# Will this change to a Trainium2 kernel pass its check?

The kernel runs 3 model parts in a row (qformer, siglip, santa) on the 8 cores of one Trainium2 chip. It is written with Tile and Bass and kept as a source tree under src/, which a build step joins into one file. The check builds it, runs it in the instruction-level simulator with the race detector on, and compares the outputs with a reference. The source before the change passes.

## The change

~~~diff
--- a/src/common/norm.py
+++ b/src/common/norm.py
@@ -46,12 +46,12 @@
         fill.pop(0)(s)
     pe.wait(a)
     a = pe.did(chain(nc, var, [(ones[:], sq[:, j, :]) for j in [*range(own), *range(twice)]]))
-    if fill:
-        fill.pop(0)(s)
     act.wait(a)
     a = act.did(nc.scalar.activation(rstd, var, ACT.Ln, scale=1.0 / (128 * n), bias=k.consts.eps(eps)))
     act.wait(a)
     a = act.did(nc.scalar.activation(rstd, rstd, ACT.Exp, scale=-0.5))
+    if fill:
+        fill.pop(0)(s)
     dve.wait(a, g)
     return out, dve.did(nc.vector.tensor_tensor(out, out, over(rstd, n), ALU.mult))
 
--- a/src/common/setup.py
+++ b/src/common/setup.py
@@ -17,6 +17,7 @@
         nc.vector.wait_ge(k.eye_sem, 16)
         s.dve.did(nc.vector.tensor_copy(c.ident[:], c.id32[:]))
         c.fill(k, s)
+        k.warm.fill(k, s)
         heads.zeros(k, s, p)
         s.pool.settle()
         s.pool.did(nc.gpsimd.memset(k.stack3.raw[:], 0.0))
--- /dev/null
+++ b/src/common/warm.py
@@ -0,0 +1,11 @@
+BANK = 7
+class Warm:
+    def __init__(self, put, dtype):
+        self.source = put("warm", [128, 512], dtype)
+    def fill(self, k, s):
+        s.pool.settle()
+        return s.pool.did(k.nc.gpsimd.memset(self.source[:], 1.0))
+def warm(k, n):
+    for _ in range(n):
+        k.nc.tensor.matmul(k.arena.bank(BANK), lhsT=k.consts.ones[:], rhs=k.warm.source[:], start=True, stop=True)
+
--- a/src/qformer/layer.py
+++ b/src/qformer/layer.py
@@ -3,32 +3,38 @@
 from src.common.lines import Section
 from src.common.matmul import blocks_of, fold
 from src.common.out_proj import project
+from src.common.warm import warm
 from src.qformer import cross_attention, heads, inputs, memory, residual, self_attention
 from src.qformer.plan import CROSS, MEMORY, SELF
 ALU = mybir.AluOpType
 BLOCKS = (128, 128, 128)
 def self_half(k, p):
     with Section(k, "q_self") as s:
+        warm(k, 8)
         marks = inputs.turn_x(k, s, p)
-        a = k.stack.turn(k, s, 7)
+        a = k.stack.turn(k, s, 6)
         for line in (s.act, s.dve, s.pool):
             line.wait(a)
         b = heads.mask_bias(k, s, p, "q_b_q", 0)
         s.act.wait(b)
         marks = self_attention.project(k, s, p, marks)
-        own = lambda s: inputs.turn_own(k, s, p, 7, a)
-        fill = [lambda s: memory.turn(k, s, p, own(s))]
+        fill = [lambda s: memory.turn(k, s, p, inputs.turn_own(k, s, p, 6, a))]
         self_attention.run(k, s, p, marks, fill)
     k.x.scatter("mix0", p.mix_got[0][:], p.mix_give[:])
-def out_half(k, p, n, w, names, before=None, fill=()):
-    with Section(k, f"q_out{n}") as s:
-        if before:
-            before(s)
-        ps, a = project(k, s, w, lambda c: p.mix_got[n][:, c, :], 8, 6, 0)
-        residual.close(k, s, p, ps, a, names, fill)
-    k.x.gather(f"x{n}", p.x_all[n][:], p.x_give[:].rearrange("p j t -> p (j t)"))
+def first_out(k, p):
+    with Section(k, "q_out0") as s:
+        keys = lambda b, *tiles: memory.keys(k, s, p, b, tiles)
+        keys(0, 0, 1)
+        ps, a = project(k, s, p.w_o, lambda c: p.mix_got[0][:, c, :], 8, 6, 0)
+        marks = []
+        def rest(s):
+            memory.keys_out(k, s, p, 0, marks[-1])
+            memory.keys_out(k, s, p, 1, keys(1, 0, 1, 2, 3))
+        fill = [lambda s: keys(0, 2), lambda s: marks.append(keys(0, 3)), rest]
+        residual.close(k, s, p, ps, a, ("q_g_a", "q_b_a", None), fill)
+    k.x.gather("x0", p.x_all[0][:], p.x_give[:].rearrange("p j t -> p (j t)"))
+    k.x.scatter("k", p.kT[:], p.k_give[:])
 def values(k, p):
-    k.x.scatter("k", p.kT[:], p.k_give[:])
     with Section(k, "q_values") as s:
         a = k.stack2.turn(k, s, 5)
         s.dve.wait(a)
@@ -48,15 +54,17 @@
         marks = down(k, s, p.w_down, p.hid, marks, 6, BLOCKS, p.y_give, (3, 4, 5))
         s.hand(p.y_give, *marks)
         k.stack3.turn(k, s, 6)
+        warm(k, 12)
     k.x.scatter("y", p.y_got[:], p.y_give[:])
-def first_out(k, p):
-    fill = [lambda s: memory.keys(k, s, p, 1, (0, 1)), lambda s: memory.keys(k, s, p, 1, (2, 3))]
-    out_half(k, p, 0, p.w_o, ("q_g_a", "q_b_a", None), lambda s: memory.keys(k, s, p, 0, range(4)), fill)
-    values(k, p)
 def second_out(k, p):
-    out_half(k, p, 1, p.w_co, ("q_g_c", "q_b_c", "q_b_down"))
+    with Section(k, "q_out1") as s:
+        warm(k, 8)
+        ps, a = project(k, s, p.w_co, lambda c: p.mix_got[1][:, c, :], 8, 6, 0)
+        fill = [lambda s: warm(k, 2), lambda s: warm(k, 3), lambda s: warm(k, 14)]
+        residual.close(k, s, p, ps, a, ("q_g_c", "q_b_c", "q_b_down"), fill)
+    k.x.gather("x1", p.x_all[1][:], p.x_give[:].rearrange("p j t -> p (j t)"))
 def close(k, s, p):
     ps = k.arena.bank(0)[:, 0:192]
     a = s.pe.did(fold(k.nc, k.consts.ident, ps, p.y_got))
-    return residual.close(k, s, p, ps.rearrange("p (j t) -> p j t", t=32), a, ("q_g_m", "q_b_m", None), end=True)
+    return residual.close(k, s, p, ps.rearrange("p (j t) -> p j t", t=32), a, ("q_g_m", "q_b_m", None), [lambda s: warm(k, 2), lambda s: warm(k, 3), lambda s: warm(k, 4)], end=True)
 
--- a/src/qformer/memory.py
+++ b/src/qformer/memory.py
@@ -4,24 +4,24 @@
 def starts(c):
     return c // 2 * 192 + c % 2 * 64
 def turn(k, s, p, free):
-    for bank, (lo, hi) in zip(MEMORY, ((0, 8), (8, 11))):
-        if lo:
-            s.pe.wait(free)
-        ps, ins = turn_blocks(k, [p.mem_nat[:, 128 * j : 128 * j + 128] for j in range(lo, hi)], bank, 128)
+    for lo, hi in ((0, 8), (8, 11)):
+        s.pe.wait(free)
+        ps, ins = turn_blocks(k, [p.mem_nat[:, 128 * j : 128 * j + 128] for j in range(lo, hi)], MEMORY[0], 128)
         a = s.pe.did(ins)
         s.act.wait(a)
-        s.act.did(k.nc.scalar.copy(p.memT[:, lo:hi, :], ps))
+        free = s.act.did(k.nc.scalar.copy(p.memT[:, lo:hi, :], ps))
 def keys(k, s, p, b, tiles):
     nc, ps = k.nc, k.arena.bank(MEMORY[b])
     for t in tiles:
         at, here = starts(4 * b + t), ps[:, 128 * t : 128 * t + 128]
         chain(nc, here, [(p.w_ck[:, j, at : at + 128], p.memT[:, j, :]) for j in range(11)], stop=False)
         ins = nc.tensor.matmul(here, lhsT=p.rows[:, at : 128 + at], rhs=k.consts.ones[0:1, :], start=False, stop=True)
-    if 3 in tiles:
-        a = s.pe.did(ins)
-        s.act.wait(a)
-        a = s.act.did(nc.scalar.copy(p.k_give[:, 4 * b : 4 * b + 4, :], ps.rearrange("p (s r) -> p s r", r=128)))
-        s.hand(MEMORY[b], a)
+    return s.pe.did(ins)
+def keys_out(k, s, p, b, ready):
+    s.act.wait(ready)
+    ps = k.arena.bank(MEMORY[b])
+    a = s.act.did(k.nc.scalar.copy(p.k_give[:, 4 * b : 4 * b + 4, :], ps.rearrange("p (s r) -> p s r", r=128)))
+    s.hand(MEMORY[b], a)
 def values(k, s, p):
     nc = k.nc
     for b, bank in enumerate(MEMORY):
--- a/src/qformer/plan.py
+++ b/src/qformer/plan.py
@@ -1,8 +1,8 @@
 from src.common.arena import BF, F32
 from src.common.attend import Rings
 SELF = Rings(rows=(0, 1), shifted=(2, 3), sums=(5,), outputs=(4,))
-CROSS = Rings(rows=(0, 1), shifted=(2, 3), sums=(5, 7), outputs=(4, 6))
-MEMORY = (6, 7)
+CROSS = Rings(rows=(0, 1), shifted=(2, 3), sums=(5,), outputs=(4, 6))
+MEMORY = (6, 5)
 class Plan:
     def __init__(self, m):
         p = m.early.put
--- a/src/santa/layer.py
+++ b/src/santa/layer.py
@@ -3,7 +3,7 @@
 def turn_keys(k, p):
     with Section(k, "t_keys") as s:
         s.pool.did(k.nc.gpsimd.memset(p.q_got[:, 8:16, :], 0.0))
-        keys.turn(k, s, p, (4, 5, 6, 7))
+        keys.turn(k, s, p, (3, 4, 5, 6))
 def attention_half(k, p):
     dma = k.v_row_sem
     with Section(k, "t_new") as s:
@@ -18,7 +18,7 @@
 def out_half(k, p):
     nc, ones, ident = k.nc, k.consts.ones, k.consts.ident
     with Section(k, "t_out") as s:
-        ps = k.arena.bank(7)[0:96, 0:256]
+        ps = k.arena.bank(0)[0:96, 0:256]
         nc.tensor.matmul(ps, lhsT=ones[0:1, 0:96], rhs=p.rows[:, 128:384], start=True, stop=False)
         res = p.res_got[:].rearrange("p c (b i) -> p (c b) i", i=2)
         for i in range(2):
--- a/src/schedule.py
+++ b/src/schedule.py
@@ -7,6 +7,7 @@
 from src.common.rows_out import natural, store
 from src.common.setup import more_vectors, setup
 from src.common.stream import Stream
+from src.common.warm import Warm
 from src.common.vectors import Columns, Stack
 from src.qformer import layer as qformer
 from src.qformer import load as qformer_load
@@ -43,7 +44,7 @@
         self.stack, self.stack2, self.stack3 = Stack(put, "stack", 21), Stack(put, "stack2", 40), Stack(put, "stack3", 100)
         columns = Columns(self.stack, self.stack2, self.stack3)
         self.col, self.wide = columns.col, columns.wide
-        self.stream = Stream(self)
+        self.stream, self.warm = Stream(self), Warm(put, BF)
         self.y0_all = self.nc.dram_tensor("y0_all", [256, 768], BF)
         self.y1_all = self.nc.dram_tensor("y1_all", [256, 1152], BF)
 def between(k, p, s):
@@ -75,6 +76,7 @@
         st.after(p.mix_got[0])
         qformer_load.cross(k, p, st, pid)
         qformer.first_out(k, p)
+        qformer.values(k, p)
         st.after(p.x_all[0])
         qformer_load.late(k, p, st)
         siglip_load.vectors(k, k.stack3)
--- a/src/siglip/attention.py
+++ b/src/siglip/attention.py
@@ -9,7 +9,7 @@
 def project(k, s, p):
     nc, pe = k.nc, s.pe
     marks = []
-    for i, bank in enumerate((4, 5, 6, 7)):
+    for i, bank in enumerate((4, 5, 6, 3)):
         ps = k.arena.bank(bank)[0:108, 0:256]
         a = pe.did(chain(nc, ps, [(p.w_qkv[:, j, i, :], blocks_of(p.x_all[0], 32, j)) for j in range(9)]))
         bias = k.col(f"s_pack{i}", parts=108)
--- a/src/siglip/layer.py
+++ b/src/siglip/layer.py
@@ -3,6 +3,7 @@
 from src.common.lines import Section
 from src.common.matmul import blocks_of, fold
 from src.common.out_proj import project
+from src.common.warm import warm
 from src.siglip import attention as heads
 from src.siglip import residual
 from src.siglip.config import FF_BLOCKS
@@ -13,6 +14,7 @@
 def attention(k, p):
     with Section(k, "s_attention") as s:
         heads.run(k, s, p)
+        warm(k, 10)
     k.x.scatter("s_mix", p.mix_got[:], p.mix_give[:])
 def out(k, p):
     with Section(k, "s_out") as s:
@@ -27,6 +29,7 @@
         marks = up(k, s, p.w_up, lambda j: blocks_of(p.x_all[1], 32, j), 9, FF_BLOCKS, lambda m: bias(k, m), p.hid, (0, 1, 2))
         marks = down(k, s, p.w_down, p.hid, marks, 9, FF_BLOCKS, p.y_give, (3, 4, 5, 6))
         s.hand(p.y_give, *marks)
+        warm(k, 12)
     k.x.scatter("s_y", p.y_got[:], p.y_give[:])
 def close(k, s, p):
     ps = k.arena.bank(0)[:, 0:288]
--- a/src/siglip/plan.py
+++ b/src/siglip/plan.py
@@ -1,6 +1,6 @@
 from src.common.arena import BF, F32
 from src.common.attend import Rings
-ATTEND = Rings(rows=(0, 1), shifted=(2, 3), sums=(5,), outputs=(6, 7))
+ATTEND = Rings(rows=(0, 1), shifted=(2, 3), sums=(5,), outputs=(6, 4))
 class Plan:
     def __init__(self, m):
         p = m.siglip.put
--- a/src/siglip/residual.py
+++ b/src/siglip/residual.py
@@ -1,5 +1,6 @@
 from concourse import mybir
 from src.common.norm import layer_norm, total
+from src.common.warm import warm
 ALU = mybir.AluOpType
 def enter(k, s, p, y0T, ready):
     nc, wide = k.nc, k.wide
@@ -11,7 +12,7 @@
         s.dve.did(nc.vector.tensor_tensor(p.xb[:, lo:hi, :], y0T[:, 0 : hi - lo, :], wide("s_b_o", 32, lo, hi), ALU.add))
 def middle(k, s, p, ps, ready):
     nc, wide = k.nc, k.wide
-    out, a = layer_norm(k, s, total(k, ps, p.xb, p.r), [ready], 9, 0, 32, 1e-6, lambda lo, hi: wide("s_g_m", 32, lo, hi), 1)
+    out, a = layer_norm(k, s, total(k, ps, p.xb, p.r), [ready], 9, 0, 32, 1e-6, lambda lo, hi: wide("s_g_m", 32, lo, hi), 1, [lambda s: warm(k, 2), lambda s: warm(k, 3), lambda s: warm(k, 14)])
     s.dve.wait(a)
     a = s.dve.did(nc.vector.tensor_tensor(p.x_give[:], out, wide("s_b_m", 32), ALU.add))
     s.hand(p.x_give, a)
~~~

## Review

The change moves PSUM banks, adds warm matmuls into bank 7 and splits the memory keys. How do Section, the line waits, settle and hand in src/common/lines.py order one section after another?

~~~text
$ cat -n src/common/lines.py | sed -n '1,43p'
1	import re
2	class Line:
3	    def __init__(self, engine, sem):
4	        self.engine, self.sem, self.n = engine, sem, 0
5	    def did(self, ins):
6	        ins.then_inc(self.sem, 1)
7	        self.n += 1
8	        return self, self.n
9	    def wait(self, *marks):
10	        for line, n in marks:
11	            self.engine.wait_ge(line.sem, n)
12	    def settle(self):
13	        if self.n:
14	            self.engine.wait_ge(self.sem, self.n)
15	class Section:
16	    def __init__(self, k, name):
17	        self.k, self.name, self.done, self.handed = k, name, {}, set()
18	        nc = k.nc
19	        self.pe, self.act = Line(nc.tensor, k.sems["pe"]), Line(nc.scalar, k.sems["act"])
20	        self.dve, self.pool = Line(nc.vector, k.sems["dve"]), Line(nc.gpsimd, k.sems["pool"])
21	        self.lines = self.pe, self.act, self.dve, self.pool
22	    def hand(self, tensor, *marks):
23	        tensor = self.k.arena.psum[tensor] if isinstance(tensor, int) else tensor
24	        for line, n in marks:
25	            self.done.setdefault((line.sem, n), []).append(tensor[:])
26	        self.handed.add(tensor.name)
27	    def counted(self, sem, total, *tensors):
28	        self.done[(sem, total)] = [t[:] for t in tensors]
29	        self.handed |= {t.name for t in tensors}
30	    def __enter__(self):
31	        self.guard = self.k.tc.tile_critical(name=self.name, done=self.done)
32	        self.guard.__enter__()
33	        return self
34	    def __exit__(self, kind, value, trace):
35	        if kind is None:
36	            body = " ".join(map(str, self.k.nc.cur_bb.bb.instructions))
37	            named = dict.fromkeys(re.findall(r"sym_ap\(([^)]*)\)", body))
38	            tensors = self.k.arena.tensors
39	            rest = [tensors[n][:] for n in named if n in tensors and n not in self.handed]
40	            for line in self.lines:
41	                if line.n:
42	                    self.done.setdefault((line.sem, line.n), []).extend(rest)
43	        return self.guard.__exit__(kind, value, trace)
~~~

Lines 36 to 42 of lines.py name as done, at each counted line's last value, the tiles of a section that were not handed; handed tiles stand at their own marks (lines 22 to 26); a matmul without did raises no count. Which banks does src/qformer/layer.py use before the change?

~~~text
$ cat -n src/qformer/layer.py | sed -n '1,61p'
1	from concourse import mybir
2	from src.common.ffn import down, up
3	from src.common.lines import Section
4	from src.common.matmul import blocks_of, fold
5	from src.common.out_proj import project
6	from src.qformer import cross_attention, heads, inputs, memory, residual, self_attention
7	from src.qformer.plan import CROSS, MEMORY, SELF
8	ALU = mybir.AluOpType
9	BLOCKS = (128, 128, 128)
10	def self_half(k, p):
11	    with Section(k, "q_self") as s:
12	        marks = inputs.turn_x(k, s, p)
13	        a = k.stack.turn(k, s, 7)
14	        for line in (s.act, s.dve, s.pool):
15	            line.wait(a)
16	        b = heads.mask_bias(k, s, p, "q_b_q", 0)
17	        s.act.wait(b)
18	        marks = self_attention.project(k, s, p, marks)
19	        own = lambda s: inputs.turn_own(k, s, p, 7, a)
20	        fill = [lambda s: memory.turn(k, s, p, own(s))]
21	        self_attention.run(k, s, p, marks, fill)
22	    k.x.scatter("mix0", p.mix_got[0][:], p.mix_give[:])
23	def out_half(k, p, n, w, names, before=None, fill=()):
24	    with Section(k, f"q_out{n}") as s:
25	        if before:
26	            before(s)
27	        ps, a = project(k, s, w, lambda c: p.mix_got[n][:, c, :], 8, 6, 0)
28	        residual.close(k, s, p, ps, a, names, fill)
29	    k.x.gather(f"x{n}", p.x_all[n][:], p.x_give[:].rearrange("p j t -> p (j t)"))
30	def values(k, p):
31	    k.x.scatter("k", p.kT[:], p.k_give[:])
32	    with Section(k, "q_values") as s:
33	        a = k.stack2.turn(k, s, 5)
34	        s.dve.wait(a)
35	        s.dve.did(k.nc.vector.tensor_tensor(p.xb[:], p.xb[:], k.wide("q_b_co", 32), ALU.add))
36	        s.pool.wait(a)
37	        heads.mask_bias(k, s, p, "q_b_cq", 1)
38	        memory.values(k, s, p)
39	    k.x.scatter("v", p.v[:], p.v_give[:])
40	def cross_half(k, p):
41	    with Section(k, "q_cross") as s:
42	        cross_attention.run(k, s, p)
43	    k.x.scatter("mix1", p.mix_got[1][:], p.mix_give[:])
44	def ffn(k, p, beside):
45	    with Section(k, "q_ffn") as s:
46	        beside(s)
47	        marks = up(k, s, p.w_up, lambda j: blocks_of(p.x_all[1], 32, j), 6, BLOCKS, lambda m: k.col("q_b_up", m), p.hid, (0, 1, 2))
48	        marks = down(k, s, p.w_down, p.hid, marks, 6, BLOCKS, p.y_give, (3, 4, 5))
49	        s.hand(p.y_give, *marks)
50	        k.stack3.turn(k, s, 6)
51	    k.x.scatter("y", p.y_got[:], p.y_give[:])
52	def first_out(k, p):
53	    fill = [lambda s: memory.keys(k, s, p, 1, (0, 1)), lambda s: memory.keys(k, s, p, 1, (2, 3))]
54	    out_half(k, p, 0, p.w_o, ("q_g_a", "q_b_a", None), lambda s: memory.keys(k, s, p, 0, range(4)), fill)
55	    values(k, p)
56	def second_out(k, p):
57	    out_half(k, p, 1, p.w_co, ("q_g_c", "q_b_c", "q_b_down"))
58	def close(k, s, p):
59	    ps = k.arena.bank(0)[:, 0:192]
60	    a = s.pe.did(fold(k.nc, k.consts.ident, ps, p.y_got))
61	    return residual.close(k, s, p, ps.rearrange("p (j t) -> p j t", t=32), a, ("q_g_m", "q_b_m", None), end=True)
~~~

Line 33 turns stack2 through bank 5 in the section in which line 38 calls memory.values, and the change makes MEMORY (6, 5). In src/qformer/memory.py, does values wait before its matmuls write the second bank?

~~~text
$ cat -n src/qformer/memory.py | sed -n '1,35p'
1	from src.common.matmul import chain
2	from src.common.turn import turn_blocks
3	from src.qformer.plan import MEMORY
4	def starts(c):
5	    return c // 2 * 192 + c % 2 * 64
6	def turn(k, s, p, free):
7	    for bank, (lo, hi) in zip(MEMORY, ((0, 8), (8, 11))):
8	        if lo:
9	            s.pe.wait(free)
10	        ps, ins = turn_blocks(k, [p.mem_nat[:, 128 * j : 128 * j + 128] for j in range(lo, hi)], bank, 128)
11	        a = s.pe.did(ins)
12	        s.act.wait(a)
13	        s.act.did(k.nc.scalar.copy(p.memT[:, lo:hi, :], ps))
14	def keys(k, s, p, b, tiles):
15	    nc, ps = k.nc, k.arena.bank(MEMORY[b])
16	    for t in tiles:
17	        at, here = starts(4 * b + t), ps[:, 128 * t : 128 * t + 128]
18	        chain(nc, here, [(p.w_ck[:, j, at : at + 128], p.memT[:, j, :]) for j in range(11)], stop=False)
19	        ins = nc.tensor.matmul(here, lhsT=p.rows[:, at : 128 + at], rhs=k.consts.ones[0:1, :], start=False, stop=True)
20	    if 3 in tiles:
21	        a = s.pe.did(ins)
22	        s.act.wait(a)
23	        a = s.act.did(nc.scalar.copy(p.k_give[:, 4 * b : 4 * b + 4, :], ps.rearrange("p (s r) -> p s r", r=128)))
24	        s.hand(MEMORY[b], a)
25	def values(k, s, p):
26	    nc = k.nc
27	    for b, bank in enumerate(MEMORY):
28	        ps = k.arena.bank(bank)[:, 0:384]
29	        chain(nc, ps, [(p.memT[:, j, :], p.w_cv[:, j, 384 * b : 384 * b + 384]) for j in range(11)], stop=False)
30	        a = s.pe.did(nc.tensor.matmul(ps, lhsT=k.consts.ones[0:1, :], rhs=p.rows[:, 768 + 384 * b : 1152 + 384 * b], start=False, stop=True))
31	        give = p.v_give[:].rearrange("p (j e) c -> p j e c", e=2)
32	        line, copy = (s.dve, nc.vector.tensor_copy) if b else (s.act, nc.scalar.copy)
33	        line.wait(a)
34	        for e in range(2):
35	            line.did(copy(give[:, 2 * b : 2 * b + 2, e, :], ps.rearrange("p (j c) -> p j c", c=192)[:, :, 64 * e : 64 * e + 128]))
~~~

memory.py lines 28 to 30 would write bank 5 from PE with no wait. How does src/common/vectors.py turn a stack through its bank, which engine drains the bank, and which mark does it return?

~~~text
$ cat -n src/common/vectors.py | sed -n '1,31p'
1	from src.common.arena import BF, F32
2	from src.common.lines import Section
3	class Stack:
4	    def __init__(self, put, name, rows, dtype=BF):
5	        self.rows, self.used, self.at, self.parts = rows, 0, {}, []
6	        self.raw = put(name + "_raw", [rows, 128], dtype)
7	        self.cols = put(name + "_cols", [128, rows], F32)
8	    def add(self, name, src, rows, width=128, start=0, same_rows=False):
9	        if not same_rows:
10	            self.at[name] = (self.used, rows)
11	            self.used += rows
12	        r0 = self.at[name][0]
13	        assert self.used <= self.rows, name
14	        self.parts.append((self.raw[r0 : r0 + rows, start : start + width], src.rearrange("(r w) -> r w", w=width)))
15	    def turn(self, k, s, bank):
16	        ps = k.arena.bank(bank, BF)[:, 0 : self.rows]
17	        a = s.pe.did(k.nc.tensor.transpose(ps, self.raw[:], k.consts.ident[0 : self.rows, 0 : self.rows]))
18	        s.dve.wait(a)
19	        return s.dve.did(k.nc.vector.tensor_copy(self.cols[:], ps))
20	class Columns:
21	    def __init__(self, *stacks):
22	        self.stacks = stacks
23	    def find(self, name):
24	        return next((st.cols, *st.at[name]) for st in self.stacks if name in st.at)
25	    def col(self, name, i=0, parts=128, start=0):
26	        cols, c, _ = self.find(name)
27	        return cols[start : start + parts, c + i : c + i + 1]
28	    def wide(self, name, width, lo=0, hi=None):
29	        cols, c, rows = self.find(name)
30	        hi = rows if hi is None else hi
31	        return cols[:, c + lo : c + hi].unsqueeze(2).broadcast_to([128, hi - lo, width])
~~~

DVE reads bank 5 at vectors.py line 19, and memory.values would write it from PE with no wait. Does mask_bias in src/qformer/heads.py put a PE wait on DVE between them?

~~~text
$ cat -n src/qformer/heads.py | sed -n '1,33p'
1	from concourse import mybir
2	ALU = mybir.AluOpType
3	ACT = mybir.ActivationFunctionType
4	def queries(k, s, p, ps, ready, name, which):
5	    nc, act, dve, col, m = k.nc, s.act, s.dve, k.col, k.col("mask")
6	    low, up = slice(0, 64), slice(64, 128)
7	    dve.wait(ready)
8	    a = dve.did(nc.vector.tensor_scalar(p.qz[low, 0, :], ps[low, 0:128], col(name, parts=64), None, ALU.add))
9	    act.wait(ready)
10	    b = act.did(nc.scalar.activation(p.qz[up, 1, :], ps[up, 128:256], ACT.Identity, bias=col(name, parts=64, start=64)))
11	    c = dve.did(nc.vector.tensor_scalar(p.qz[low, 2, :], ps[low, 128:256], col(name, parts=64), m[low, :], ALU.add, ALU.mult))
12	    bias = p.masked_bias[up, which : which + 1]
13	    d = act.did(nc.scalar.activation(p.qz[up, 2, :], ps[up, 0:128], ACT.Identity, bias=bias, scale=m[up, :]))
14	    return [a], [b], [c, d]
15	def zeros(k, s, p):
16	    for rows, u in ((slice(64, 128), 0), (slice(0, 64), 1)):
17	        s.pool.settle()
18	        s.pool.did(k.nc.gpsimd.memset(p.qz[rows, u, :], 0.0))
19	def mask_bias(k, s, p, name, which):
20	    s.pool.settle()
21	    return s.pool.did(k.nc.gpsimd.tensor_tensor(p.masked_bias[:, which : which + 1], k.col(name), k.col("mask"), ALU.mult))
22	def finish(k, s, p):
23	    nc, dve, m = k.nc, s.dve, k.col("mask")
24	    g = p.mix_give[:].rearrange("p s t -> p (s t)")
25	    def run(u, o, r, marks):
26	        dve.wait(*marks)
27	        if u < 2:
28	            rows = slice(64 * u, 64 * u + 64)
29	            return dve.did(nc.vector.tensor_tensor(g[rows, 128 * u : 128 * u + 128], o[rows, :], r[rows, :], ALU.mult))
30	        for rows, cols in ((slice(0, 64), slice(128, 256)), (slice(64, 128), slice(0, 128))):
31	            a = dve.did(nc.vector.scalar_tensor_tensor(g[rows, cols], o[rows, :], m[rows, :], r[rows, :], ALU.mult, ALU.mult))
32	        return a
33	    return run
~~~

Lines 19 to 21 of heads.py call settle on the Pool line and do one product; no PE wait is there. Does chain in src/common/matmul.py contain a wait that orders the second write of bank 5 after the DVE copy?

~~~text
$ cat -n src/common/matmul.py | sed -n '1,9p'
1	def chain(nc, out, pairs, start=True, stop=True):
2	    last = len(pairs) - 1
3	    for i, (lhsT, rhs) in enumerate(pairs):
4	        ins = nc.tensor.matmul(out, lhsT=lhsT, rhs=rhs, start=start and i == 0, stop=stop and i == last)
5	    return ins
6	def blocks_of(x_all, width, j):
7	    return x_all[:].rearrange("p c (j t) -> p c j t", t=width)[:, :, j, :]
8	def fold(nc, ident, ps, got):
9	    return chain(nc, ps, [(ident[:], got[:, c, :]) for c in range(8)])
~~~

matmul.py lines 1 to 5 hold matmuls alone, so bank 5 in q_values has no PE wait. CROSS loses bank 7 from sums and ATTEND takes 4. Does src/common/attend.py wait for the earlier readers of reused ring banks?

~~~text
$ cat -n src/common/attend.py | sed -n '1,80p'
1	from concourse import mybir
2	from src.common.arena import BF, F32
3	from src.common.matmul import chain
4	ALU = mybir.AluOpType
5	ACT = mybir.ActivationFunctionType
6	class Rings:
7	    def __init__(self, rows, shifted, sums, outputs):
8	        self.rows, self.shifted, self.sums, self.outputs = rows, shifted, sums, outputs
9	    def banks(self):
10	        return [*self.rows, *self.shifted, *self.sums, *self.outputs]
11	def attend(k, s, units, tiles, values, scale, rings, scratch, finish, fill=()):
12	    nc, ones, ident = k.nc, k.consts.ones, k.consts.ident
13	    pe, act, dve = s.pe, s.act, s.dve
14	    diag, pT, maxes, recip = scratch
15	    pieces = -(-tiles // 4)
16	    each = tiles // pieces
17	    value, value_marks = values
18	    fill, read, turned, exped, freed, summed = list(fill), [], [], [], [], []
19	    def maxima(u):
20	        q, keys, ready = units[u]
21	        pe.wait(*ready)
22	        for c in range(pieces):
23	            i = u * pieces + c
24	            if i >= len(rings.rows):
25	                pe.wait(read[i - len(rings.rows)])
26	            ps = k.arena.bank(rings.rows[i % len(rings.rows)])[:, 0 : 128 * each]
27	            a = pe.did(nc.tensor.matmul(ps, lhsT=q, rhs=keys[:, 128 * each * c : 128 * each * (c + 1)], start=True, stop=True))
28	            dve.wait(a)
29	            read.append(dve.did(nc.vector.tensor_reduce(maxes[:, 2 * u + c : 2 * u + c + 1], ps, mybir.AxisListType.X, ALU.max)))
30	        top, a = maxes[:, 2 * u : 2 * u + 1], read[-1]
31	        if pieces == 2:
32	            dve.wait(a)
33	            a = dve.did(nc.vector.tensor_tensor(top, top, maxes[:, 2 * u + 1 : 2 * u + 2], ALU.max))
34	        dve.wait(a)
35	        turned.append(dve.did(nc.vector.tensor_scalar(diag[:, u, :], ident[:], top, -1.0, ALU.mult, ALU.mult)))
36	    def weights(u):
37	        q, keys, _ = units[u]
38	        pe.wait(turned[u])
39	        for c in range(pieces):
40	            i = u * pieces + c
41	            if i >= len(rings.shifted):
42	                pe.wait(exped[i - len(rings.shifted)])
43	            ps = k.arena.bank(rings.shifted[i % len(rings.shifted)])[:, 0 : 128 * each]
44	            shift = diag[:, u, :].unsqueeze(1).broadcast_to([128, each, 128])
45	            nc.tensor.matmul(ps, lhsT=ones[:], rhs=shift, start=True, stop=False)
46	            for t in range(each):
47	                at = 128 * (each * c + t)
48	                ins = nc.tensor.matmul(ps[:, 128 * t : 128 * t + 128], lhsT=keys[:, at : at + 128], rhs=q, start=False, stop=t == each - 1)
49	            a = pe.did(ins)
50	            act.wait(a)
51	            exped.append(act.did(nc.scalar.activation(pT[:, u, each * c : each * (c + 1), :], ps, ACT.Exp, scale=scale)))
52	    def weigh(u):
53	        if u >= len(rings.sums):
54	            pe.wait(summed[u - len(rings.sums)])
55	        if u >= len(rings.outputs):
56	            pe.wait(freed[u - len(rings.outputs)])
57	        total = k.arena.bank(rings.sums[u % len(rings.sums)])[:, 0:128]
58	        for c in range(pieces):
59	            pe.wait(exped[u * pieces + c])
60	            pairs = [(ones[:], pT[:, u, t, :]) for t in range(each * c, each * (c + 1))]
61	            ins = chain(nc, total, pairs, start=c == 0, stop=c == pieces - 1)
62	        a = pe.did(ins)
63	        r = recip[:, 128 * (u % 4) : 128 * (u % 4) + 128]
64	        dve.wait(a)
65	        summed.append(dve.did(nc.vector.reciprocal(r, total)))
66	        pe.wait(*value_marks)
67	        parts = value(u, 0).shape[1]
68	        o = k.arena.bank(rings.outputs[u % len(rings.outputs)])[0:parts, 0:128]
69	        a = pe.did(chain(nc, o, [(value(u, t), pT[:, u, t, :]) for t in range(tiles)]))
70	        freed.append(finish(u, o, r, (summed[u], a)))
71	    n = len(units)
72	    for step in range(n + 2):
73	        if step < n:
74	            maxima(step)
75	        if fill:
76	            fill.pop(0)(s)
77	        if 0 <= step - 1 < n:
78	            weights(step - 1)
79	        if 0 <= step - 2:
80	            weigh(step - 2)
~~~

attend.py lines 53 to 56 wait for earlier readers of sums and outputs. The change gives siglip's project bank 3, a shifted bank. What orders its readers before attend?

~~~text
$ cat -n src/siglip/attention.py | sed -n '1,45p'
1	from concourse import mybir
2	from src.common.arena import BF
3	from src.common.attend import attend
4	from src.common.matmul import blocks_of, chain
5	from src.siglip.config import SCALE
6	from src.siglip.plan import ATTEND
7	ALU = mybir.AluOpType
8	ACT = mybir.ActivationFunctionType
9	def project(k, s, p):
10	    nc, pe = k.nc, s.pe
11	    marks = []
12	    for i, bank in enumerate((4, 5, 6, 7)):
13	        ps = k.arena.bank(bank)[0:108, 0:256]
14	        a = pe.did(chain(nc, ps, [(p.w_qkv[:, j, i, :], blocks_of(p.x_all[0], 32, j)) for j in range(9)]))
15	        bias = k.col(f"s_pack{i}", parts=108)
16	        if i % 2:
17	            s.act.wait(a)
18	            marks.append(s.act.did(nc.scalar.activation(p.qk[:, i, :], ps, ACT.Identity, bias=bias)))
19	        else:
20	            s.dve.wait(a)
21	            marks.append(s.dve.did(nc.vector.tensor_scalar(p.qk[:, i, :], ps, bias, None, ALU.add)))
22	    return marks
23	def turn_values(k, s, p, ready):
24	    ps = k.arena.bank(4, BF)[:, 0:352].rearrange("p (t i c) -> p t i c", t=2, c=44)
25	    s.pe.wait(*ready)
26	    for t in range(2):
27	        for i in range(4):
28	            ins = k.nc.tensor.transpose(ps[:, t, i, :], p.qk[64:108, i, 128 * t : 128 * t + 128], k.consts.ident[64:108, 64:108])
29	    a = s.pe.did(ins)
30	    s.act.wait(a)
31	    return s.act.did(k.nc.scalar.copy(p.v[:].rearrange("p t (i c) -> p t i c", c=36), ps[:, :, :, 8:44]))
32	def run(k, s, p):
33	    marks = project(k, s, p)
34	    values = []
35	    fill = [lambda s: None, lambda s: values.append(turn_values(k, s, p, marks))]
36	    units = [(p.qk[0:72, 2 * h, 128 * a : 128 * a + 128], p.qk[0:72, 2 * h + 1, :], marks[2 * h : 2 * h + 2]) for h in range(2) for a in range(2)]
37	    value = lambda u, t: p.v[:, t, 72 * (u // 2) : 72 * (u // 2) + 72]
38	    give = p.mix_give[:].rearrange("p s (h t) -> p s h t", h=2)
39	    def finish(u, o, r, marks):
40	        s.dve.wait(*marks)
41	        out = give[:, 4 * (u % 2) : 4 * (u % 2) + 4, u // 2, :]
42	        halves = [ap.rearrange("p (s t) -> p s t", t=32) for ap in (o, r[0:72, :])]
43	        return s.dve.did(k.nc.vector.tensor_tensor(out, *halves, ALU.mult))
44	    a = attend(k, s, units, 2, (value, values), SCALE, ATTEND, k.attn.views(4, 2), finish, fill)
45	    s.hand(p.mix_give, a)
~~~

Line 25 of attention.py makes PE wait on the four marks before weights(1) reaches bank 3 and weigh reaches 5, 6 and 4, and attend.py line 66 waits for bank 4's copy. What wait frees bank 6 in src/qformer/inputs.py?

~~~text
$ cat -n src/qformer/inputs.py | sed -n '1,20p'
1	from concourse import mybir
2	from src.common.turn import turn_blocks
3	ALU = mybir.AluOpType
4	def turn_x(k, s, p):
5	    nc = k.nc
6	    xT = p.xT[:].rearrange("p j (c i) -> p j c i", i=32)
7	    marks = []
8	    for g, (rows, tokens, slots) in enumerate(((96, slice(0, 12), slice(0, 8)), (80, slice(12, 32), slice(0, 4)), (80, slice(12, 32), slice(4, 8)))):
9	        ps, ins = turn_blocks(k, [p.x_nat[g][:, 128 * j : 128 * j + 128] for j in range(6)], g, rows)
10	        a = s.pe.did(ins)
11	        line, copy = (s.act, nc.scalar.copy) if g == 1 else (s.dve, nc.vector.tensor_copy)
12	        line.wait(a)
13	        marks.append(line.did(copy(xT[:, :, slots, tokens], ps.rearrange("p j (c i) -> p j c i", c=slots.stop - slots.start))))
14	    return marks
15	def turn_own(k, s, p, bank, free):
16	    s.pe.wait(free)
17	    ps, ins = turn_blocks(k, [p.x_own[:, 128 * j : 128 * j + 128] for j in range(6)], bank, 32)
18	    a = s.pe.did(ins)
19	    s.dve.wait(a)
20	    return s.dve.did(k.nc.vector.tensor_tensor(p.xb[:], ps, k.wide("q_b_o", 32), ALU.add))
~~~

inputs.py line 16 waits. Bank 5 in q_values stays open. Do the interpreter stubs state when an unordered access counts as a race?

~~~text
$ grep -rnE '(\b[Rr]aces?\b|[Rr]ace (detector|condition)|RaceCond|happens.before)' lib/concourse
(library or docs, not printed)
~~~

The result pointed to race_detector.pyi lines 41 to 54, where RaceCondition and PsumBankConflict are declared, and to line 141, which mentions RaceCondition. What does that stub say of accesses that no semaphore orders, and of PE and another engine in one bank?

~~~text
$ cat -n lib/concourse/race_detector.pyi | sed -n '1,80p'
(library or docs, not printed)
~~~

By the stub, accesses of two engines to one PSUM bank conflict when they share a 32-partition quadrant and no order stands between them, reads included. Bank 5 in q_values fits that. Does the check report bank 5 in q_values, where PE overwrites what DVE reads?

## Verdict

1. The change frees bank 7 for unmarked warm matmuls and moves MEMORY from (6, 7) to (6, 5).
2. Risk that weighs most, q_values: layer.py line 33 transposes stack2 into bank 5, and DVE copies it out (vectors.py lines 16 to 19). memory.py lines 27 to 30 then write bank 6 and bank 5. Before, the second bank was 7, so no wait was needed. Now PE has no wait on that DVE copy: mask_bias holds Pool work alone (heads.py lines 20 and 21), chain holds matmuls alone, and values lets ACT and DVE wait on PE. The detector's stub calls unordered accesses of two engines to one bank in a shared 32-partition quadrant a conflict, so a likely earlier copy in time does not help.
3. q_self: inputs.py line 16 and the new wait(free) order bank 6. Closed.
4. CROSS with one sums bank: attend.py lines 53 to 56 wait. Closed.
5. siglip banks 3 and 4: attention.py line 25 and attend.py line 66. Closed.
6. Outcome: data race on bank 5.

Forecast: data race.

## The check

~~~text
tile_stack_qformer_siglip_santa.py: 42 modules, 1274 lines
E   concourse.bass_interp.WorkerRaceCondition: Worker process crashed during simulation: 1 (exit code 1), 2 (exit code 1), 3 (exit code 1), 4 (exit code 1), 5 (exit code 1), 6 (exit code 1), 7 (exit code 1), 8 (exit code 1)
E   Worker 1 raised bass_rust.PsumBankConflict: PSUM bank conflict (core 0): PE WRITE(bank5) and the earlier DVE READ(bank5) both use PSUM bank 5, partitions 0-31, and nothing orders them: the earlier instruction is DVE instruction #28 and engine PE is only synchronized with DVE instructions through #24. Two engines may not access one 2048-byte PSUM bank within the same 32-partition quadrant at the same time, reads included and whether or not their bytes overlap (here partitions 0-127 on DVE and 0-127 on PE): the bank is one single-ported RAM per partition and the hardware does not arbitrate. On trn2 the NEFF runs to completion and NRT reports TRAINIUM_NC_ERROR_TYPE_PSUM_COLLISION (NRT_EXEC_COMPLETED_WITH_ERR, code 1004), a colliding read can return corrupted data and a colliding Activation or DVE write is mostly dropped; measured for every pairing of a PE write, an Activation read or write and a DVE read or write in one block, clean across quadrants and across banks. Order the two with a semaphore wait, or put them on different banks. (neuron-cc's scheduler fences such pairs, in a p
E   Prior Instruction I-695 : DVE TensorCopy wait:S[DMAHOSTGEN1_88]>=16 out=[dt.float32@timed_kernel/stack2_cols_110_set:[[40, 128], [1, 40]]] in=[dt.bfloat16@bank5_set:[[1024, 128], [1, 40]]]  update:S[line_dve]++1 layer=timed_kernel
E   Current Instruction I-715 :  PE Matmult out=[dt.float32@bank5_set:[[512, 128], [1, 384]]] in=[dt.bfloat16@timed_kernel/w_cv_120_set+384:[[8448, 128], [1, 384]], dt.bfloat16@timed_kernel/memT_132_set:[[1408, 128], [1, 128]]] start_tensor_calc=True stop_tensor_calc=False tile_size=(128, 128) tile_position=(0, 0)  layer=timed_kernel
E   Prior READ AP: PhysicalAccessPattern(ap=[[1024, 128], [1, 40]], offset=0, dtype=dt.bfloat16, dynamic_ap_info=None, memref='bank5', memsetref='bank5_set', shape_register=None, bass_ap=None)
E   Current WRITE AP: PhysicalAccessPattern(ap=[[512, 128], [1, 384]], offset=0, dtype=dt.float32, dynamic_ap_info=None, memref='bank5', memsetref='bank5_set', shape_register=None, bass_ap=None)
E   Prior Instruction Traceback:
E     File "test_sim_stack_qformer_siglip_santa.py", line 1161, in test_tile_stack_qformer_siglip_santa
E       _rtest()
E     File "test_sim_stack_qformer_siglip_santa.py", line 867, in test_tile_stack_qformer_siglip_santa
E       _ret = tile_stack_qformer_siglip_santa_kernel(tc, ins, outs)
E     File "src/main.py:13, in tile_stack_qformer_siglip_santa_kernel
E       schedule__run(tc, ins, outs)
E     File "src/schedule.py:79, in schedule__run
E       qformer_layer__values(k, p)
E     File "src/qformer/layer.py:39, in qformer_layer__values
E       a = k.stack2.turn(k, s, 5)
E     File "src/common/vectors.py:19, in turn
E       return s.dve.did(k.nc.vector.tensor_copy(self.cols[:], ps))
E   Current Instruction Traceback:
E     File "test_sim_stack_qformer_siglip_santa.py", line 1161, in test_tile_stack_qformer_siglip_santa
E       _rtest()
E     File "test_sim_stack_qformer_siglip_santa.py", line 867, in test_tile_stack_qformer_siglip_santa
E       _ret = tile_stack_qformer_siglip_santa_kernel(tc, ins, outs)
E     File "src/main.py:13, in tile_stack_qformer_siglip_santa_kernel
E       schedule__run(tc, ins, outs)
E     File "src/schedule.py:79, in schedule__run
E       qformer_layer__values(k, p)
E     File "src/qformer/layer.py:44, in qformer_layer__values
E       qformer_memory__values(k, s, p)
E     File "src/qformer/memory.py:29, in qformer_memory__values
E       common_matmul__chain(nc, ps, [(p.memT[:, j, :], p.w_cv[:, j, 384 * b : 384 * b + 384]) for j in range(11)], stop=False)
E     File "src/common/matmul.py:4, in common_matmul__chain
E       ins = nc.tensor.matmul(out, lhsT=lhsT, rhs=rhs, start=start and i == 0, stop=stop and i == last)
E   (The other workers' errors are in this exception's `raised`, and on stderr.)
1 failed
~~~

## Finding the cause

The run reported PE's write of bank 5 at memory.py line 29 against DVE's read at vectors.py line 19, as traced. Of the two ways that the message offers, a semaphore wait or different banks, the second calls for another bank for one of the two accesses. Which lines in src/qformer, now with the change, name banks by number or through MEMORY, CROSS and SELF?

~~~text
$ grep -rnE 'bank\(|MEMORY|CROSS|SELF|\.turn\(|turn_own|Section\(|project\(' src/qformer
src/qformer/self_attention.py:6:from src.qformer.plan import SELF
src/qformer/self_attention.py:9:def project(k, s, p, ready):
src/qformer/self_attention.py:11:    kps, qps = a.bank(3)[:, 0:256], a.bank(4)[:, 0:256]
src/qformer/self_attention.py:12:    vps = a.bank(5)[:, 0:256].rearrange("p (t c) -> p t c", c=128)
src/qformer/self_attention.py:28:    a = attend(k, s, units, 2, (value, [values]), SCALE, SELF, k.attn.views(3, 2), heads.finish(k, s, p), fill)
src/qformer/layer.py:8:from src.qformer.plan import CROSS, MEMORY, SELF
src/qformer/layer.py:12:    with Section(k, "q_self") as s:
src/qformer/layer.py:15:        a = k.stack.turn(k, s, 6)
src/qformer/layer.py:20:        marks = self_attention.project(k, s, p, marks)
src/qformer/layer.py:21:        fill = [lambda s: memory.turn(k, s, p, inputs.turn_own(k, s, p, 6, a))]
src/qformer/layer.py:25:    with Section(k, "q_out0") as s:
src/qformer/layer.py:28:        ps, a = project(k, s, p.w_o, lambda c: p.mix_got[0][:, c, :], 8, 6, 0)
src/qformer/layer.py:38:    with Section(k, "q_values") as s:
src/qformer/layer.py:39:        a = k.stack2.turn(k, s, 5)
src/qformer/layer.py:47:    with Section(k, "q_cross") as s:
src/qformer/layer.py:51:    with Section(k, "q_ffn") as s:
src/qformer/layer.py:56:        k.stack3.turn(k, s, 6)
src/qformer/layer.py:60:    with Section(k, "q_out1") as s:
src/qformer/layer.py:62:        ps, a = project(k, s, p.w_co, lambda c: p.mix_got[1][:, c, :], 8, 6, 0)
src/qformer/layer.py:67:    ps = k.arena.bank(0)[:, 0:192]
src/qformer/inputs.py:15:def turn_own(k, s, p, bank, free):
src/qformer/plan.py:3:SELF = Rings(rows=(0, 1), shifted=(2, 3), sums=(5,), outputs=(4,))
src/qformer/plan.py:4:CROSS = Rings(rows=(0, 1), shifted=(2, 3), sums=(5,), outputs=(4, 6))
src/qformer/plan.py:5:MEMORY = (6, 5)
src/qformer/memory.py:3:from src.qformer.plan import MEMORY
src/qformer/memory.py:9:        ps, ins = turn_blocks(k, [p.mem_nat[:, 128 * j : 128 * j + 128] for j in range(lo, hi)], MEMORY[0], 128)
src/qformer/memory.py:14:    nc, ps = k.nc, k.arena.bank(MEMORY[b])
src/qformer/memory.py:22:    ps = k.arena.bank(MEMORY[b])
src/qformer/memory.py:24:    s.hand(MEMORY[b], a)
src/qformer/memory.py:27:    for b, bank in enumerate(MEMORY):
src/qformer/memory.py:28:        ps = k.arena.bank(bank)[:, 0:384]
src/qformer/cross_attention.py:5:from src.qformer.plan import CROSS
src/qformer/cross_attention.py:7:    ps = k.arena.bank(5)[:, 0:256]
src/qformer/cross_attention.py:12:    a = attend(k, s, units, 8, (lambda u, t: p.v[:, t, :], []), SCALE, CROSS, k.attn.views(3, 8), heads.finish(k, s, p))
~~~

The grep showed that q_values names bank 5 at layer.py line 39 and MEMORY's banks 6 and 5 in memory.values; bank 4 stands in q_self and CROSS, other sections. Does the check pass when stack2 is turned through bank 4?

The message names PE's write of bank 5 at src/qformer/memory.py line 29 against DVE's earlier read of bank 5 at src/common/vectors.py line 19. Both lie in the section q_values: layer.py line 39 transposes stack2 into bank 5 and DVE copies it out, and then memory.values runs on PE, first in bank 6 and then in bank 5, with no wait on that copy. PE knows DVE through instruction 24, while the copy is number 28. Inside a section Tile adds no such order. The line of the change that set it off is MEMORY = (6, 5) in src/qformer/plan.py, formerly (6, 7): it moved the second half of the values onto the bank that stack2.turn holds, which stayed at 5.

~~~diff
--- a/src/qformer/layer.py
+++ b/src/qformer/layer.py
@@ -36,7 +36,7 @@
     k.x.scatter("k", p.kT[:], p.k_give[:])
 def values(k, p):
     with Section(k, "q_values") as s:
-        a = k.stack2.turn(k, s, 5)
+        a = k.stack2.turn(k, s, 4)
         s.dve.wait(a)
         s.dve.did(k.nc.vector.tensor_tensor(p.xb[:], p.xb[:], k.wide("q_b_co", 32), ALU.add))
         s.pool.wait(a)
~~~

The conflict on bank 5 should disappear, since q_values then uses bank 4 for stack2 and banks 6 and 5 for the values. Tile orders bank 4 against q_self and q_cross at the section edges. The check likely passes, with MEMORY and the warm matmuls as the change set them.

~~~text
tile_stack_qformer_siglip_santa.py: 42 modules, 1274 lines
Relative error of output 0 in the simulator: 3.462e-03
Relative error of output 1 in the simulator: 4.529e-03
Relative error of output 2 in the simulator: 5.235e-03
1 passed
~~~

## Why

The change set MEMORY in src/qformer/plan.py to (6, 5), while src/qformer/layer.py still turned stack2 through bank 5 in the section q_values. There DVE copies bank 5 out at src/common/vectors.py line 19, and PE then writes bank 5 at src/qformer/memory.py line 29, with no PE wait on that copy between them. The check raised PsumBankConflict on this pair: the copy was DVE instruction 28, and PE was synchronized with DVE only through 24. Moving stack2.turn from bank 5 to bank 4, and nothing else, made the check pass. In these runs, q_values failed when stack2.turn and memory.values shared a bank without a PE wait on the copy, and held when their banks differed: 5 against 6 and 7 before the change, 4 against 6 and 5 at the end.

Read before the verdict: src/common/lines.py:1-43, src/qformer/layer.py:1-61, src/qformer/memory.py:1-35, src/common/vectors.py:1-31, src/qformer/heads.py:1-33, src/common/matmul.py:1-9, src/common/attend.py:1-80, src/siglip/attention.py:1-45, src/qformer/inputs.py:1-20, lib/concourse/race_detector.pyi:1-80.
